# Will this change to a Trainium2 kernel pass its check?

The kernel runs 3 model parts in a row (dcn, ernie, nllbd) on the 8 cores of one Trainium2 chip. It is written with Tile and Bass and kept as a source tree under src/, which a build step joins into one file. The check builds it, runs it in the instruction-level simulator with the race detector on, and compares the outputs with a reference. The source before the change passes.

## The change

~~~diff
--- a/src/common/exchange.py
+++ b/src/common/exchange.py
@@ -4,7 +4,7 @@
 from concourse.replica_groups import PhysicalAddress, logical_to_physical_core_id
 from src.common.dims import CORES, GROUPS
 POOL = mybir.EngineType.Pool
-FIXED, RATE = 3.0, 0.15e6
+FIXED, RATE = 4.0, 0.11e6
 AHEAD = 2.0
 ALL_ENGINES = 16
 def address(arm, rank: int):
@@ -58,13 +58,13 @@
         self._broadcast(name, src, fill, repeat=pattern, sizes=sizes)
     def scatter(self, name: str, src, pattern: str, sizes=None, fill: bool = False) -> None:
         self._broadcast(name, src, fill, rearrange=pattern, sizes=sizes)
-    def landed(self, name: str, share: float = 0.0):
+    def landed(self, name: str, goal=None):
         while name not in self.arrival:
             self.send_deferred()
             assert name in self.arrival or not self.kit.long_done, f"{name} is never sent"
             if name not in self.arrival:
-                yield 0.0, 1.0, 0.0
-        yield from self.kit.clock.until(self.arrival[name], share)
+                yield 0.0, 1.0, None
+        yield 0.0, max(0.0, self.arrival[name] - self.kit.clock.now), goal
     def swap_pairs(self, name: str, pieces: list) -> None:
         out, sem = self.landings[name], self.sem[name]
         for arm in self.kit.tc.SwitchCoreId([POOL]):
--- a/src/common/mm.py
+++ b/src/common/mm.py
@@ -2,6 +2,7 @@
 CYCLE = 1 / 1950
 LEAST = 0.026
 WARM_BANK = 5
+SLOW = 0.2
 def busy(count: int, columns: int) -> float:
     return count * max(LEAST, columns * CYCLE)
 def accumulate(nc, out, pairs, first: bool = True, last: bool = True):
@@ -33,7 +34,7 @@
     return accumulate(nc, ps, pairs)
 def warm(kit, microseconds: float) -> None:
     some, n = kit.sb("warm"), 256
-    count = int(microseconds / busy(1, n))
+    count = int(microseconds / SLOW)
     if count > 0:
         ps = kit.arena.bank(WARM_BANK, (P, n), F32, "ps_warm")
         accumulate(kit.nc, ps[:], [(some[:, :P], some[:])] * count)
--- a/src/common/weave.py
+++ b/src/common/weave.py
@@ -1,39 +1,72 @@
+LIGHT, MEDIUM, HEAVY = range(3)
 class Clock:
     def __init__(self):
         self.now = 0.0
-    def until(self, when: float, share: float = 0.0):
-        yield 0.0, max(0.0, when - self.now), share
 REST = 1.0
-LEAST = 1.8
+LEAST = 0.8
 class Fill:
     def __init__(self, clock: Clock, chain, after_unit):
-        self.clock, self.chain, self.after_unit, self.light, self.ready = clock, chain, after_unit, False, 0.0
+        self.clock, self.chain, self.after_unit, self.weight, self.ready = clock, chain, after_unit, HEAVY, 0.0
+        self.units: dict[str, int] = {}
+        self.stage, self.finished = "", set()
         self.in_light = False
-    def spend(self, budget: float, end: float, only_light: bool) -> None:
-        self.in_light = only_light
-        while budget > 0.0 and self.ready < max(end, self.clock.now + 0.1) and not (only_light and not self.light):
-            self.clock.now = max(self.clock.now, self.ready)
-            unit = next(self.chain, None)
-            self.after_unit()
-            if unit is None:
-                return
-            busy, gap, *network = unit
-            if network:
-                self.ready = self.clock.now + gap
-            else:
-                budget -= busy + gap
-                self.clock.now += busy + gap
+        self.done = False
+    def enter(self, stage: str, weight: int) -> None:
+        self.stage, self.weight, self.units[stage] = stage, weight, 0
+    def finish(self, stage: str) -> None:
+        self.finished.add(stage)
+        self.weight = LIGHT
+    def _unit(self) -> float:
+        self.clock.now = max(self.clock.now, self.ready)
+        unit = next(self.chain, None)
+        self.after_unit()
+        if unit is None:
+            self.done = True
+            return 0.0
+        if self.stage:
+            self.units[self.stage] += 1
+        busy, gap, *network = unit
+        if network:
+            self.ready = self.clock.now + gap
+            return 0.0
+        self.clock.now += busy + gap
+        return busy + gap
+    def spend(self, budget: float, weight: int) -> None:
+        self.in_light = True
+        end = self.clock.now + budget
+        while not self.done and self.clock.now < end - 0.2 and self.ready < end and self.weight <= weight:
+            self._unit()
+    def reach(self, goal) -> None:
+        stage, units = goal if isinstance(goal, tuple) else (goal, 1e9)
+        self.in_light = False
+        while not self.done and not (stage in self.finished or self.units.get(stage, 0) >= units):
+            self._unit()
 def weave(clock: Clock, long, fill: Fill, warm, between, at_end) -> None:
-    for busy, gap, *share in long:
+    for busy, gap, *goal in long:
         clock.now += busy
         between()
         end = clock.now + gap
-        if share:
-            fill.spend(abs(share[0]), end, share[0] < 0.0)
+        if goal:
+            if goal[0]:
+                fill.reach(goal[0])
         elif gap >= LEAST:
-            fill.spend(gap, end, True)
+            fill.spend(gap, MEDIUM)
         warm(end - clock.now - REST)
         clock.now = max(clock.now, end)
     at_end()
-    fill.spend(1e9, 1e9, False)
+    fill.reach("all of it")
+def beside(main, side, room: float = 0.0):
+    gap = 0.0
+    for busy, more, *_ in main:
+        yield busy, 0.0
+        gap += more + room
+        while gap > 0.3:
+            unit = next(side, None)
+            if unit is None:
+                yield 0.0, gap
+                break
+            yield unit[0], 0.0
+            gap -= unit[0]
+        gap = min(gap, 0.3) if gap > 0 else gap
+    yield from side
 
--- a/src/ernie/mlp.py
+++ b/src/ernie/mlp.py
@@ -3,7 +3,7 @@
 from src.ernie import shares
 from src.ernie.config import HIDDEN
 KH = HIDDEN // P
-def up(kit, ring, c):
+def up(kit, ring, c, beside=None):
     nc, wg, wu, hid = kit.nc, kit.sb("ernie.wg"), kit.sb("ernie.wu"), kit.sb(f"ernie.hidT.{c.name}")
     every, n = kit.sb(f"ernie.h2T.all.{c.name}"), c.tokens
     pending: list = []
@@ -16,6 +16,8 @@
         while pending and (all_of_them or not c.fills or not kit.fill.in_light or len(pending) > 1):
             multiply(*pending.pop(0))
     for m in range(KH):
+        if beside and m:
+            yield 0.0, 0.0, beside(m)
         ps = ring.next((P, 2, n if 2 * n <= HALF else HALF), F32)[:, :, :n]
         for i, w in enumerate((wg, wu)):
             pairs = [(w[:, k, m * P : (m + 1) * P], every[:, :, k, :]) for k in range(KD)]
--- a/src/plan.py
+++ b/src/plan.py
@@ -6,19 +6,19 @@
 from src.nllbd import plan as nllbd
 LONG = [
     ("dcn.in", 0, 8), ("dcn.c0", 8, 13), ("dcn.d1", 12, 22), ("dcn.d2", 21, 36), ("dcn.c1", 25, 36),
-    ("dcn.d3", 35, 40), ("dcn.c2", 39, 52), ("ernie.norm", 51, 59), ("nllbd.mem", 56, 66), ("ernie.qkv.a", 63, 71),
-    ("ernie.attn.a", 68, 74), ("ernie.o.a", 71, 81), ("ernie.x1.a", 78, 90), ("ernie.up.a", 87, 95),
-    ("ernie.down.a", 92, 105), ("ernie.out.a", 102, 107), ("nllbd.in", 104, 119), ("nllbd.qkv", 116, 121),
-    ("nllbd.attn", 118, 131), ("nllbd.o", 128, 136), ("nllbd.cq", 133, 142), ("nllbd.cattn", 139, 152),
-    ("nllbd.co", 149, 157), ("nllbd.up", 154, 174), ("nllbd.down", 171, 176), ("nllbd.out", 173, 214),
-    ("end", 213, 214),
+    ("dcn.d3", 35, 40), ("dcn.c2", 39, 52), ("ernie.norm", 51, 59), ("nllbd.mem", 56, 65), ("ernie.qkv.a", 62, 70),
+    ("ernie.attn.a", 67, 70), ("nllbd.ckv", 67, 74), ("ernie.o.a", 71, 81), ("ernie.x1.a", 78, 90),
+    ("ernie.up.a", 87, 97), ("ernie.down.a", 94, 108), ("ernie.out.a", 105, 110), ("nllbd.in", 107, 120),
+    ("nllbd.qkv", 117, 122), ("nllbd.attn", 119, 137), ("nllbd.o", 134, 142), ("nllbd.cq", 139, 148),
+    ("nllbd.cattn", 145, 156), ("nllbd.co", 153, 161), ("nllbd.up", 158, 178), ("nllbd.down", 175, 180),
+    ("nllbd.out", 177, 212), ("end", 211, 212),
 ]
 FILL = [
-    ("ernie.qkv.e", 72, 77), ("ernie.attn.e", 74, 80), ("ernie.qkv.b", 77, 89), ("ernie.attn.b", 86, 102),
-    ("ernie.o.b", 99, 107), ("nllbd.ckv", 104, 110), ("ernie.qkv.c", 107, 127), ("ernie.x1.b", 124, 146),
-    ("ernie.attn.c", 143, 165), ("ernie.o.c", 162, 167), ("ernie.up.b", 164, 180), ("ernie.down.b", 177, 184),
-    ("ernie.x1.c", 181, 193), ("ernie.out.b", 190, 196), ("ernie.up.c", 193, 204), ("ernie.down.c", 201, 214),
-    ("ernie.out.c", 211, 216), ("end.fill", 213, 214),
+    ("ernie.qkv.e", 72, 77), ("ernie.attn.e", 74, 81), ("ernie.qkv.b", 78, 91), ("ernie.attn.b", 88, 105),
+    ("ernie.o.b", 102, 103), ("ernie.qkv.c", 88, 133), ("ernie.x1.b", 130, 131), ("ernie.attn.c", 107, 131),
+    ("ernie.o.c", 128, 161), ("ernie.up.b", 158, 173), ("ernie.down.b", 170, 171), ("ernie.x1.c", 149, 193),
+    ("ernie.out.b", 190, 191), ("ernie.up.c", 177, 196), ("ernie.down.c", 193, 211), ("ernie.out.c", 208, 214),
+    ("end.fill", 211, 212),
 ]
 STAGES = [Stage(*s) for s in LONG] + [Stage(*s, fills=True) for s in FILL]
 FIRST, LAST = "dcn.in", "end"
--- a/src/schedule.py
+++ b/src/schedule.py
@@ -4,7 +4,7 @@
 from src.common.kit import Kit
 from src.common.mm import warm
 from src.common.vectors import Vectors
-from src.common.weave import Fill, weave
+from src.common.weave import HEAVY, LIGHT, MEDIUM, Fill, beside, weave
 from src.dcn import cross, deep, pairs, tail
 from src.dcn import enter as dcn_enter
 from src.ernie import attention, mlp, oproj, qkv, rope
@@ -17,7 +17,7 @@
 from src.nllbd import mlp as nllbd_mlp
 OUTPUTS = {"out0": (4, SHARE), "out1.a": (1, SHARE // 2), "out1.e": (1, SHARE // 2), "out1.b": (1, SHARE), "out1.c": (1, SHARE)}
 EXCHANGES = {
-    "ernie.hT.all.a": (9.0, 12.0), "ernie.osum.in.a": (5.5, 4.5), "ernie.h2T.all.a": (5.5, 7.0), "ernie.part.in.a": (5.5, 3.5),
+    "ernie.hT.all.a": (8.0, 12.0), "ernie.osum.in.a": (5.5, 4.5), "ernie.h2T.all.a": (5.5, 7.0), "ernie.part.in.a": (5.5, 3.5),
     "nllbd.in": (4.0, 14.0), "nllbd.mix.own": (4.0, 18.0), "nllbd.mix.cross": (4.0, 14.0), "nllbd.hid.all": (9.0, 3.0),
 }
 def run(tc, ins, outs) -> None:
@@ -97,76 +97,81 @@
     yield 2.0, 0.0
     yield from stage("nllbd.mem", memory.turned(kit, kit.ring(0, 4)))
     yield from landed("ernie.hT.all.a")
+    ckv = memory.products(kit, kit.ring(0, 4))
     yield from stage("ernie.qkv.a", qkv.run(kit, kit.ring(4, 4), QUERIES["a"]))
-    yield from stage("ernie.attn.a", attention.attend(kit, "a", (0,), kit.ring(4, 2), kit.ring(6, 1), kit.ring(7, 1)))
+    attention_a = attention.attend(kit, "a", (0,), kit.ring(4, 2), kit.ring(6, 1), kit.ring(7, 1))
+    kit.enter("nllbd.ckv")
+    yield from stage("ernie.attn.a", beside(attention_a, ckv))
     yield from stage("ernie.o.a", oproj.run(kit, high, A))
-    yield from landed("ernie.osum.in.a", 5.5)
+    yield from landed("ernie.osum.in.a", "ernie.attn.e")
     yield from stage("ernie.x1.a", oproj.norm(kit, high, A))
-    yield from landed("ernie.h2T.all.a", 6.0)
+    yield from landed("ernie.h2T.all.a", "ernie.qkv.b")
     kit.vec.turn("nllbd.norms", high)
-    yield from stage("ernie.up.a", mlp.up(kit, high, A))
+    yield from stage("ernie.up.a", mlp.up(kit, high, A, beside=lambda m: ("ernie.attn.b", 4 * m)))
     yield from stage("ernie.down.a", mlp.down(kit, high, A))
     y0.own()
-    yield from landed("ernie.part.in.a", 8.0)
+    yield from landed("ernie.part.in.a", "ernie.o.b")
     yield from stage("ernie.out.a", ernie_leave.run(kit, high, A))
     yield from stage("nllbd.in", nllbd_enter.send(kit))
-    yield from landed("nllbd.in", 6.0)
+    yield from landed("nllbd.in", ("ernie.attn.c", 5))
     nllbd_enter.begin(kit)
     yield 0.0, 1.5
     yield from narrow.norm(kit, high, kit.sb("nllbd.in"), "a", parts=2)
     yield from stage("nllbd.qkv", narrow.qkv(kit, high))
     yield from stage("nllbd.attn", attend.own(kit, high))
-    yield from landed("nllbd.mix.own", 7.0)
+    yield from landed("nllbd.mix.own", "ernie.x1.b")
     yield from stage("nllbd.o", residual.run(kit, high, "o", kit.sb("nllbd.in")))
     yield from stage("nllbd.cq", narrow.norm(kit, high, kit.sb("nllbd.x"), "c"))
     yield from narrow.cross_q(kit, high)
     yield from stage("nllbd.cattn", attend.cross(kit, high))
-    yield from landed("nllbd.mix.cross", 6.0)
+    yield from landed("nllbd.mix.cross", "ernie.x1.c")
     yield from stage("nllbd.co", residual.run(kit, high, "co", kit.sb("nllbd.x")))
     yield from stage("nllbd.up", narrow.norm(kit, high, kit.sb("nllbd.x"), "m"))
     yield from nllbd_mlp.up(kit, high)
     y0.finish()
     y1a.own()
     y1a.finish()
-    yield from landed("nllbd.hid.all", 10.0)
+    yield from landed("nllbd.hid.all", "ernie.down.b")
     yield from stage("nllbd.down", nllbd_mlp.down(kit, high))
     yield from stage("nllbd.out", nllbd_leave.send(kit))
 def filling_chain(kit):
     low, most, landed = kit.ring(0, 4), kit.ring(0, 5), kit.net.landed
-    def stage(name: str, chain, light: bool = False):
-        kit.fill.light = light
+    def stage(name: str, chain, weight: int = HEAVY):
+        kit.fill.enter(name, weight)
         yield 0.0, 0.0
         kit.enter(name)
         yield from chain
-    low_attention = kit.ring(0, 4), kit.ring(4, 1), kit.ring(5, 1)
-    yield from stage("ernie.qkv.e", qkv.run(kit, low, QUERIES["e"]))
-    yield from stage("ernie.attn.e", attention.attend(kit, "e", (1,), *low_attention))
+        kit.fill.finish(name)
+        yield 0.0, 0.0
+    yield from stage("ernie.qkv.e", qkv.run(kit, low, QUERIES["e"]), MEDIUM)
+    yield from stage("ernie.attn.e", attention.attend(kit, "e", (1,), kit.ring(0, 4), kit.ring(4, 1), kit.ring(5, 1)))
     yield from landed("ernie.hT.all.b")
-    yield from stage("ernie.qkv.b", qkv.run(kit, low, QUERIES["b"]))
-    yield from stage("ernie.attn.b", attention.attend(kit, "b", (2, 3), *low_attention))
-    yield from stage("ernie.o.b", oproj.run(kit, most, B))
-    yield from stage("nllbd.ckv", memory.products(kit, low), light=True)
+    yield from stage("ernie.qkv.b", qkv.run(kit, low, QUERIES["b"]), MEDIUM)
     yield from landed("ernie.hT.all.c")
-    yield from stage("ernie.qkv.c", qkv.run(kit, low, QUERIES["c"]))
+    attention_b = attention.attend(kit, "b", (2, 3), kit.ring(0, 2), kit.ring(2, 1), kit.ring(3, 1))
+    kit.enter("ernie.qkv.c")
+    yield from stage("ernie.attn.b", beside(attention_b, qkv.run(kit, kit.ring(4, 2), QUERIES["c"])))
+    yield from stage("ernie.o.b", oproj.run(kit, most, B), MEDIUM)
+    attention_c = attention.attend(kit, "c", (4, 5), kit.ring(0, 4), kit.ring(4, 1), kit.ring(5, 1))
+    yield from stage("ernie.attn.c", attention_c)
+    yield from stage("ernie.o.c", oproj.run(kit, most, C), MEDIUM)
     yield from landed("ernie.osum.in.b")
     yield from stage("ernie.x1.b", oproj.norm(kit, most, B))
-    yield from stage("ernie.attn.c", attention.attend(kit, "c", (4, 5), *low_attention))
-    yield from stage("ernie.o.c", oproj.run(kit, most, C))
-    yield from landed("ernie.h2T.all.b")
-    yield from stage("ernie.up.b", mlp.up(kit, most, B), light=True)
-    yield from stage("ernie.down.b", mlp.down(kit, most, B), light=True)
     yield from landed("ernie.osum.in.c")
     yield from stage("ernie.x1.c", oproj.norm(kit, most, C))
+    yield from landed("ernie.h2T.all.b")
+    yield from stage("ernie.up.b", mlp.up(kit, most, B), LIGHT)
+    yield from stage("ernie.down.b", mlp.down(kit, most, B), LIGHT)
+    yield from landed("ernie.h2T.all.c")
+    yield from stage("ernie.up.c", mlp.up(kit, most, C), LIGHT)
     yield from landed("ernie.part.in.b")
-    yield from stage("ernie.out.b", ernie_leave.run(kit, most, B))
+    yield from stage("ernie.out.b", ernie_leave.run(kit, most, B), MEDIUM)
     for name in ("out1.e", "out1.b"):
         kit.outputs[name].send()
         kit.outputs[name].own()
-    yield from landed("ernie.h2T.all.c")
-    yield from stage("ernie.up.c", mlp.up(kit, most, C), light=True)
-    yield from stage("ernie.down.c", mlp.down(kit, most, C), light=True)
+    yield from stage("ernie.down.c", mlp.down(kit, most, C), LIGHT)
     for name in ("out1.e", "out1.b"):
         kit.outputs[name].finish()
     yield from landed("ernie.part.in.c")
-    yield from stage("ernie.out.c", ernie_leave.run(kit, most, C))
+    yield from stage("ernie.out.c", ernie_leave.run(kit, most, C), MEDIUM)
 
~~~

## Review

The change moves stage windows in src/plan.py, reorders the filling chain in src/schedule.py and interleaves attention with other chains through beside. The places where memory, banks and orders are set have to be found among the files of src/. Which files are there?

~~~text
$ wc -l src/*
    1 src/NAME
  206 src/build.py
   92 src/common/arena.py
   44 src/common/consts.py
   21 src/common/dims.py
   89 src/common/exchange.py
   39 src/common/kit.py
   39 src/common/mm.py
   45 src/common/norms.py
   31 src/common/outputs.py
   25 src/common/pipeline.py
   20 src/common/softmax.py
   50 src/common/stream.py
   57 src/common/vectors.py
   38 src/common/weave.py
    6 src/dcn/config.py
   39 src/dcn/cross.py
   52 src/dcn/deep.py
   24 src/dcn/enter.py
   17 src/dcn/pairs.py
   65 src/dcn/plan.py
   43 src/dcn/tail.py
   59 src/ernie/attention.py
   48 src/ernie/config.py
   35 src/ernie/enter.py
   17 src/ernie/leave.py
   31 src/ernie/mlp.py
   23 src/ernie/oproj.py
   89 src/ernie/plan.py
   42 src/ernie/qkv.py
   34 src/ernie/rope.py
   21 src/ernie/shares.py
   19 src/main.py
   34 src/nllbd/attend.py
    9 src/nllbd/config.py
    8 src/nllbd/enter.py
    8 src/nllbd/leave.py
   24 src/nllbd/memory.py
   21 src/nllbd/mlp.py
   22 src/nllbd/narrow.py
   61 src/nllbd/plan.py
   16 src/nllbd/residual.py
   43 src/plan.py
  171 src/schedule.py
 1878 total
~~~

The listing shows 44 files, 43 of them Python, with src/common/arena.py at 92 lines beside src/plan.py at 43. The stage windows in src/plan.py move, so memory placement comes first. How does src/common/arena.py turn windows into SBUF offsets and PSUM banks?

~~~text
$ cat -n src/common/arena.py | sed -n '1,80p'
1	from dataclasses import dataclass
2	from src.common.dims import BANK, BANKS, P, size_of
3	ALIGN = 32
4	MARGINS = ((16.0, 20.0), (12.0, 15.0), (8.0, 15.0), (5.0, 12.0), (1.0, 10.0))
5	@dataclass(frozen=True)
6	class Stage:
7	    name: str
8	    start: float
9	    end: float
10	    fills: bool = False
11	@dataclass(frozen=True)
12	class Slot:
13	    name: str
14	    shape: tuple
15	    dtype: object
16	    born: str
17	    dies: str
18	    copies: int = 1
19	    @property
20	    def stride(self) -> int:
21	        n = size_of(self.dtype)
22	        for d in self.shape[1:]:
23	            n *= d
24	        return -(-n // ALIGN) * ALIGN
25	    @property
26	    def nbytes(self) -> int:
27	        return self.stride * self.copies
28	def place(slots: list[Slot], stages: list[Stage], margins=MARGINS[-1]) -> tuple[dict[str, int], int]:
29	    near, far = margins
30	    at = {s.name: (i, s) for i, s in enumerate(stages)}
31	    life = {}
32	    for s in slots:
33	        (a, born), (b, dies) = at[s.born], at[s.dies]
34	        assert s.name not in life and born.start <= dies.end, s.name
35	        life[s.name] = (a, born, b, dies)
36	    def before(x, y) -> bool:
37	        (_, _, end, dies), (start, born, _, _) = x, y
38	        if dies.fills == born.fills:
39	            return end < start and dies.end + near <= born.start
40	        return dies.end + far <= born.start
41	    def apart(x, y) -> bool:
42	        return before(x, y) or before(y, x)
43	    done: list[tuple[int, int, tuple]] = []
44	    offsets = {}
45	    for slot in sorted(slots, key=lambda s: (-s.nbytes, life[s.name][0], life[s.name][2])):
46	        mine = life[slot.name]
47	        busy = sorted((lo, hi) for lo, hi, other in done if not apart(mine, other))
48	        start = 0
49	        for lo, hi in busy:
50	            if start + slot.nbytes <= lo:
51	                break
52	            start = max(start, hi)
53	        offsets[slot.name] = start
54	        done.append((start, start + slot.nbytes, mine))
55	    return offsets, max(hi for _, hi, _ in done)
56	class Ring:
57	    def __init__(self, arena: "Arena", first: int, count: int):
58	        assert first + count <= BANKS
59	        self.arena, self.first, self.count, self.turn = arena, first, count, 0
60	    def next(self, shape, dtype, name: str = "ps"):
61	        nbytes = size_of(dtype)
62	        for d in shape[1:]:
63	            nbytes *= d
64	        wide = -(-nbytes // BANK)
65	        if self.turn % self.count + wide > self.count:
66	            self.turn = 0
67	        bank = self.first + self.turn % self.count
68	        self.turn = (self.turn + wide) % self.count
69	        return self.arena.bank(bank, shape, dtype, name)
70	class Arena:
71	    def __init__(self, sbuf, psum, slots: list[Slot], stages: list[Stage], limit: int):
72	        self.sbuf, self.psum = sbuf, psum
73	        self.slots = {s.name: s for s in slots}
74	        for margins in MARGINS:
75	            self.offsets, self.total = place(slots, stages, margins)
76	            if self.total <= limit:
77	                break
78	        assert self.total <= limit, f"the plan takes {self.total} bytes of a partition, {limit} are there"
79	        self.tiles: dict[tuple[str, int], object] = {}
80	    def sb(self, name: str, copy: int = 0):
~~~

Lines 36 to 41 show when slots may share bytes: one stage window ends a margin before the other starts, with list order required inside one chain. The order of emission matters as well. In src/schedule.py, in which order do the setup, the long chain and the fill chain run before the change?

~~~text
$ cat -n src/schedule.py | sed -n '17,96p'
17	from src.nllbd import mlp as nllbd_mlp
18	OUTPUTS = {"out0": (4, SHARE), "out1.a": (1, SHARE // 2), "out1.e": (1, SHARE // 2), "out1.b": (1, SHARE), "out1.c": (1, SHARE)}
19	EXCHANGES = {
20	    "ernie.hT.all.a": (9.0, 12.0), "ernie.osum.in.a": (5.5, 4.5), "ernie.h2T.all.a": (5.5, 7.0), "ernie.part.in.a": (5.5, 3.5),
21	    "nllbd.in": (4.0, 14.0), "nllbd.mix.own": (4.0, 18.0), "nllbd.mix.cross": (4.0, 14.0), "nllbd.hid.all": (9.0, 3.0),
22	}
23	def run(tc, ins, outs) -> None:
24	    with tc.sbuf_pool(name="sbuf", bufs=1) as sbuf, tc.psum_pool(name="psum", bufs=1) as psum, tc.manual_schedule():
25	        kit = Kit(tc, ins, outs, sbuf, psum, plan.STAGES, plan.slots(), plan.loads())
26	        kit.vec = Vectors(kit, plan.GROUPS)
27	        landings = {name: kit.sb(name)[:] for name in plan.LANDINGS}
28	        landings |= {name: outputs.landing(kit, name, *sizes) for name, sizes in OUTPUTS.items()}
29	        with exchange.opened(kit, landings) as kit.net:
30	            dcn(kit)
31	            kit.fill = Fill(kit.clock, filling_chain(kit), kit.net.send_deferred)
32	            kit.exchanges = EXCHANGES
33	            weave(kit.clock, long_chain(kit), kit.fill, lambda us: warm(kit, us), kit.net.send_deferred, kit.end_long)
34	            kit.enter("end.fill")
35	            kit.outputs["out1.c"].send()
36	            kit.outputs["out1.c"].own()
37	            nllbd_leave.finish(kit)
38	            kit.outputs["out1.c"].finish(fence=True)
39	        kit.enter("end")
40	        print("LOG", kit.clock.now, [(n, round(t, 1)) for n, t in kit.log])
41	def make_outputs(kit) -> dict:
42	    y0, ya, yb, yc = (kit.sb(name) for name in ("dcn.y", "ernie.y.a", "ernie.y.b", "ernie.y.c"))
43	    half, out = SHARE // 2, lambda name, *args, **more: outputs.Output(kit, name, *args, **more)
44	    every = [
45	        out("out0", y0[:], 0, 0, blocks=4, pieces=4),
46	        out("out1.a", ya[:], 1, 0, part=(1, 2)),
47	        out("out1.e", yb[:half, :], 1, 0, part=(0, 2)),
48	        out("out1.b", yb[half:, :], 1, 1),
49	        out("out1.c", yc[:], 1, 2),
50	    ]
51	    return {o.name: o for o in every}
52	def dcn(kit) -> None:
53	    consts.make(kit)
54	    dcn_enter.load(kit)
55	    kit.enter("dcn.in")
56	    warm(kit, 5.0)
57	    turns = kit.ring(2, 4)
58	    dcn_enter.turned(kit, turns, 0)
59	    kit.enter("dcn.c0")
60	    tiles = cross.start(kit, kit.ring(0, 2))
61	    dcn_enter.turned(kit, turns, 1)
62	    dcn_enter.own_channels(kit)
63	    kit.vec.turn("dcn.cols", kit.ring(6, 1))
64	    cross.run(kit, 0, tiles)
65	    kit.enter("dcn.d1")
66	    deep.first(kit, kit.ring(2, 4))
67	    kit.enter("dcn.d2")
68	    sums = deep.start_second(kit, kit.ring(2, 2))
69	    kit.enter("dcn.c1")
70	    cross.run(kit, 1, pairs.banks(kit.ring(0, 2), 4))
71	    deep.second(kit, sums)
72	    kit.enter("dcn.d3")
73	    sums = deep.last(kit, kit.ring(4, 4))
74	    kit.enter("dcn.c2")
75	    tail.cross(kit, kit.ring(0, 4))
76	    tail.norm(kit)
77	    rope.double(kit)
78	    warm(kit, 3.0)
79	    kit.vec.turn("ernie.cols", kit.ring(3, 1))
80	    tail.finish(kit, sums)
81	def long_chain(kit):
82	    high, landed = kit.ring(6, 2), kit.net.landed
83	    kit.outputs = make_outputs(kit)
84	    y0, y1a = kit.outputs["out0"], kit.outputs["out1.a"]
85	    kit.hooks = {
86	        "ernie.osum.in.a": [lambda: ernie_enter.gather(kit, 2)],
87	        "ernie.h2T.all.a": [lambda: y0.send(1)],
88	        "nllbd.in": [lambda: y0.send(1)],
89	        "nllbd.mix.own": [lambda: y0.send(2), lambda: y1a.send(1)],
90	    }
91	    def stage(name: str, chain):
92	        kit.enter(name)
93	        yield from chain
94	    yield from stage("ernie.norm", ernie_enter.run(kit, kit.ring(0, 4)))
95	    rope.tables(kit, kit.ring(2, 2))
96	    kit.vec.turn("nllbd.turned", kit.ring(7, 1))
~~~

schedule.py lines 24 to 38 wrap the chains in manual_schedule and run dcn before weave. The placement rule in arena.py lines 36 to 41 rests on the birth and death stage of each slot. Which birth and death stages do the slots of src/ernie/plan.py carry, above all those of x1.b, attn.c, o.c, x1.c and up.b, which the change reorders?

~~~text
$ cat -n src/ernie/plan.py | sed -n '10,89p'
10	def query_slots(q) -> list[Slot]:
11	    at = lambda name: f"ernie.{name}.{q.name}"
12	    n = WIDE if q.keys else CORES * q.share
13	    return [
14	        Slot(at("raw"), (P, n), BF16, at("qkv"), at("qkv"), copies=3),
15	        Slot(at("rope"), (P, n), BF16, at("qkv"), at("qkv"), copies=4),
16	        *([Slot(at("vT"), (P, n), BF16, at("qkv"), at("qkv"))] if q.keys else []),
17	    ]
18	def attention_slots(name: str, keys: int) -> list[Slot]:
19	    at = lambda part: f"ernie.{part}.{name}"
20	    return [
21	        Slot(at("p"), (P, 1, keys * P), BF16, at("attn"), at("attn"), copies=3),
22	        Slot(at("pT"), (P, keys, HEADS, P), BF16, at("attn"), at("attn"), copies=2),
23	        Slot(at("sm"), (P, 3, 1), F32, at("attn"), at("attn"), copies=4),
24	    ]
25	def chunk_slots(c) -> list[Slot]:
26	    at = lambda name: f"ernie.{name}.{c.name}"
27	    first_mix = {"a": "ernie.attn.a", "b": "ernie.attn.e", "c": "ernie.attn.c"}[c.name]
28	    return [
29	        Slot(at("mix"), (P, HEADS, CORES, c.share), BF16, first_mix, at("o")),
30	        Slot(at("osum"), (P, CORES, KD, c.share), BF16, at("o"), at("x1")),
31	        Slot(at("x1T"), (P, KD, c.share), F32, at("x1"), at("out")),
32	        Slot(at("x1g"), (P, KD, c.share), F32, at("x1"), at("x1")),
33	        Slot(at("sq"), (P, KD, c.share), BF16, at("x1"), at("x1")),
34	        Slot(at("ms"), (c.share, 1), F32, at("x1"), at("x1")),
35	        Slot(at("diag"), (c.share, c.share), F32, at("x1"), at("x1")),
36	        Slot(at("h2T"), (P, KD, c.share), BF16, at("x1"), at("up")),
37	        Slot(at("th"), (P, c.tokens), F32, at("up"), at("up"), copies=2),
38	        Slot(at("act"), (P, c.tokens), F32, at("up"), at("up"), copies=2),
39	        Slot(at("hidT"), (P, KH, c.tokens), BF16, at("up"), at("down")),
40	        Slot(at("part"), (P, CORES, KD, c.share), BF16, at("down"), at("out")),
41	        Slot(at("yT"), (P, KD, c.share), BF16, at("out"), at("out")),
42	        Slot(at("y"), (c.share, D), BF16, at("out"), "end" if c is A else "end.fill"),
43	    ]
44	def landings(born: str) -> list[Slot]:
45	    out = [Slot(f"ernie.hT.all.{name}", (P, CORES, KD, SHARE), BF16, born, f"ernie.qkv.{last}") for name, last in zip("abc", "ebc")]
46	    for c in CHUNKS:
47	        at = lambda name: f"ernie.{name}.{c.name}"
48	        out += [
49	            Slot(at("osum.in"), (P, CORES, KD, c.share), BF16, born, at("x1")),
50	            Slot(at("h2T.all"), (P, CORES, KD, c.share), BF16, born, at("up")),
51	            Slot(at("part.in"), (P, CORES, KD, c.share), BF16, born, at("out")),
52	        ]
53	    return out
54	def slots() -> list[Slot]:
55	    qkv, attn = "ernie.qkv.c", "ernie.attn.c"
56	    out = [slot for q in QUERIES.values() for slot in query_slots(q)] + [slot for c in CHUNKS for slot in chunk_slots(c)]
57	    out += [slot for name, keys in (("a", 2), ("e", 2), ("b", 4), ("c", BLOCKS)) for slot in attention_slots(name, keys)]
58	    return out + [
59	        *(Slot(f"ernie.hT.{name}", (P, KD, SHARE), BF16, "ernie.norm", "ernie.attn.a") for name in "abc"[:PARTS]),
60	        Slot("ernie.wq", (P, KD, HEADS * P), BF16, "dcn.in", qkv),
61	        Slot("ernie.wk", (P, KD, P), BF16, "dcn.in", qkv),
62	        Slot("ernie.wv", (P, KD, P), BF16, "dcn.in", qkv),
63	        Slot("ernie.wo", (P, HEADS, D), BF16, "dcn.c2", f"ernie.o.{C.name}"),
64	        Slot("ernie.wg", (P, KD, HIDDEN), BF16, "ernie.norm", f"ernie.up.{C.name}"),
65	        Slot("ernie.wu", (P, KD, HIDDEN), BF16, "ernie.norm", f"ernie.up.{C.name}"),
66	        Slot("ernie.wd", (P, KH, D), BF16, "dcn.c2", f"ernie.down.{C.name}"),
67	        Slot("ernie.cs", (P, 2, BLOCKS, 64), BF16, "dcn.in", "ernie.norm"),
68	        Slot("ernie.cs2", (P, 2, BLOCKS, 64, 2), BF16, "dcn.c2", "ernie.norm"),
69	        Slot("ernie.cosT", (P, TOKENS), BF16, "ernie.norm", qkv),
70	        Slot("ernie.sinT", (P, TOKENS), BF16, "ernie.norm", qkv),
71	        Slot("ernie.y0T", (P, KD, MINE), BF16, "ernie.norm", f"ernie.x1.{C.name}"),
72	        Slot("ernie.y0g", (P, KD, MINE), F32, "ernie.norm", "ernie.norm"),
73	        Slot("ernie.junk", (P, HALF), BF16, "dcn.c2", "dcn.c2", copies=2),
74	        Slot("ernie.ss", (P, 2), F32, "dcn.c2", "ernie.norm"),
75	        Slot("ernie.diag", (P, MINE), F32, "ernie.norm", "ernie.norm"),
76	        Slot("ernie.qT", (P, HEADS, TOKENS), BF16, "ernie.qkv.a", attn),
77	        Slot("ernie.kT", (P, TOKENS), BF16, "ernie.qkv.a", attn),
78	        Slot("ernie.v", (P, BLOCKS, P), BF16, "ernie.qkv.a", attn),
79	    ]
80	def loads():
81	    heads = [blocks("ernie.wk", "ernie_w_k", KD, 0, P), blocks("ernie.wq", "ernie_w_q", KD, 0, HEADS * P), blocks("ernie.wv", "ernie_w_v", KD, 0, P)]
82	    return {
83	        "cols": [g.load() for g in GROUPS],
84	        "rope": [rope.load()],
85	        "heads": heads,
86	        "out": [blocks("ernie.wo", "ernie_w_o", HEADS, 0, D)],
87	        "up": [blocks("ernie.wg", "ernie_w_gate", KD, 0, HIDDEN), blocks("ernie.wu", "ernie_w_up", KD, 0, HIDDEN)],
88	        "down": [blocks("ernie.wd", "ernie_w_down", KH, 0, D)],
89	    }
~~~

The order of the chains must be compared with arrivals and semaphores. How do the exchanges of src/common/exchange.py send and defer?

~~~text
$ cat -n src/common/exchange.py | sed -n '10,89p'
10	def address(arm, rank: int):
11	    logical = arm.logical - arm.logical % CORES + rank
12	    return PhysicalAddress.from_phys(logical_to_physical_core_id(logical, arm.node_id_4), node_id=arm.node_id_4)
13	def target(arm, rank: int) -> dict:
14	    pa = address(arm, rank)
15	    return {"pid": pa.pnc, "routing_id": pa.rid, "dma_engine_mask": get_dma_mask_from_physical(arm.pa.phys, pa.phys)}
16	def incoming(arm, rank: int) -> int:
17	    return get_dma_mask_from_physical(address(arm, rank).phys, arm.pa.phys).bit_count()
18	class Exchange:
19	    def __init__(self, kit, cc, landings: dict):
20	        self.kit, self.cc, self.landings = kit, cc, landings
21	        self.sem = dict(zip(landings, cc.sems, strict=True))
22	        self.arrival: dict[str, float] = {}
23	        self.rings_free = 0.0
24	        self.next_send = 0.0
25	        self.deferred: list = []
26	    def _touch(self, name: str):
27	        some = self.landings[name]
28	        while len(some.shape) > 2:
29	            some = some[:, 0]
30	        return self.kit.nc.gpsimd.tensor_copy(out=self.kit.sb("fence")[:1, :1], in_=some[:1, :1])
31	    def send_deferred(self) -> None:
32	        kit, now = self.kit, self.kit.clock.now
33	        while self.deferred and (kit.long_done or now < self.next_send - AHEAD):
34	            name, src, form = self.deferred.pop(0)
35	            self._send(name, src, form)
36	    def _send(self, name: str, src, form: dict) -> None:
37	        out, sem = self.landings[name], self.sem[name]
38	        inc = self.cc.remote_dma_broadcast_einops(out, src, remote_sem=sem, **form)
39	        self.cc.wait_inc(sem, inc, acquire=[out])
40	        start = max(self.kit.clock.now, self.rings_free)
41	        self.rings_free = start + out.nbytes() / RATE
42	        self.arrival[name] = self.rings_free + FIXED
43	    def _broadcast(self, name: str, src, fill: bool, **form) -> None:
44	        if fill:
45	            self.deferred.append((name, src, form))
46	            self.send_deferred()
47	            return
48	        self._send(name, src, form)
49	        if name in self.kit.exchanges:
50	            took, until = self.kit.exchanges[name]
51	            self.arrival[name] = self.kit.clock.now + took
52	            self.next_send = self.arrival[name] + until
53	            self.kit.event(name, self._touch(name))
54	            for send in self.kit.hooks.get(name, []):
55	                send()
56	            self.send_deferred()
57	    def gather(self, name: str, src, pattern: str, sizes=None, fill: bool = False) -> None:
58	        self._broadcast(name, src, fill, repeat=pattern, sizes=sizes)
59	    def scatter(self, name: str, src, pattern: str, sizes=None, fill: bool = False) -> None:
60	        self._broadcast(name, src, fill, rearrange=pattern, sizes=sizes)
61	    def landed(self, name: str, share: float = 0.0):
62	        while name not in self.arrival:
63	            self.send_deferred()
64	            assert name in self.arrival or not self.kit.long_done, f"{name} is never sent"
65	            if name not in self.arrival:
66	                yield 0.0, 1.0, 0.0
67	        yield from self.kit.clock.until(self.arrival[name], share)
68	    def swap_pairs(self, name: str, pieces: list) -> None:
69	        out, sem = self.landings[name], self.sem[name]
70	        for arm in self.kit.tc.SwitchCoreId([POOL]):
71	            for piece, src in pieces:
72	                self.cc.remote_dma(piece(out), src, remote_sem=sem, **target(arm, arm.logical % CORES ^ 1))
73	        self.cc.wait_inc(sem, ALL_ENGINES * len(pieces), acquire=[out])
74	    def to_first(self, name: str, piece, src) -> None:
75	        sem = self.sem[name]
76	        for arm in self.kit.tc.SwitchCoreId([POOL]):
77	            rank = arm.logical % CORES
78	            if rank:
79	                self.cc.remote_dma(piece(rank), src, remote_sem=sem, **target(arm, 0))
80	        self.rings_free = max(self.kit.clock.now, self.rings_free) + (CORES - 1) * src.nbytes() / RATE
81	    def end_first(self, name: str, pieces: int) -> None:
82	        out, sem = self.landings[name], self.sem[name]
83	        for arm in self.kit.tc.SwitchCoreId([POOL]):
84	            if arm.logical % CORES == 0:
85	                self.cc.wait_inc(sem, pieces * sum(incoming(arm, r) for r in range(1, CORES)), acquire=[out])
86	@contextmanager
87	def opened(kit, landings: dict):
88	    with kit.tc.collective(replica_groups=GROUPS, shared_outs=list(landings.values()), sems=len(landings)) as cc:
89	        yield Exchange(kit, cc, landings)
~~~

Attention is now interleaved with nllbd.ckv and ernie.qkv.c through beside. Which tiles and bank rings does src/ernie/attention.py hold across its yields?

~~~text
$ cat -n src/ernie/attention.py | sed -n '1,59p'
1	from src.common.dims import BF16, F32, HALF, P, spans
2	from src.common.mm import busy, turn
3	from src.common.softmax import divide, peak, powers
4	from src.ernie.config import HEADS, home, keys_of
5	ONE = slice(0, 1)
6	def scores(kit, ps, head: int, block: int) -> None:
7	    nc, width, masks, kT = kit.nc, keys_of(block) * P, kit.sb("masks"), kit.sb("ernie.kT")
8	    q = kit.sb("ernie.qT")[:, head, block * P : (block + 1) * P]
9	    mask = (masks[:, 0::2, :], masks[:, 1:3, :])[block] if block < 2 else masks[:, 0, :]
10	    masked = slice(width - (2 * P if block < 2 else P), width)
11	    nc.tensor.matmul(ps[:, masked], lhsT=kit.sb("ident")[:], rhs=mask, start=True, stop=False)
12	    nc.tensor.matmul(ps[:, masked], lhsT=q, rhs=kT[:, masked], start=False, stop=True)
13	    for a, n in spans(masked.start, HALF):
14	        nc.tensor.matmul(ps[:, a : a + n], lhsT=q, rhs=kT[:, a : a + n], start=True, stop=True)
15	def attend(kit, name: str, blocks, for_scores, for_turns, for_mix):
16	    nc, v = kit.nc, kit.sb("ernie.v")
17	    tile = lambda part, i: kit.sb(f"ernie.{part}.{name}", i)
18	    def begin(i: int, block: int, head: int):
19	        width = keys_of(block) * P
20	        ps = for_scores.next((P, 1, width), F32)
21	        scores(kit, ps[:, 0, :], head, block)
22	        probs, stats = tile("p", i)[:, :, :width], tile("sm", i)
23	        peak(kit, ps, stats, ONE)
24	        powers(kit, ps, probs, stats, 0)
25	        return i, block, head, probs
26	    def turned(i: int, block: int, head: int, probs) -> None:
27	        divide(kit, probs, tile("sm", i), ONE)
28	        n = keys_of(block)
29	        back = for_turns.next((P, n, P), BF16)
30	        for k in range(n):
31	            turn(kit, back[:, k, :], probs[:, 0, k * P : (k + 1) * P], P)
32	        copy = nc.scalar.copy if head == 0 or block > 1 else nc.vector.tensor_copy
33	        copy(out=tile("pT", block)[:, :n, head, :], in_=back[:])
34	    def mixed(block: int) -> None:
35	        pT, n = tile("pT", block), keys_of(block)
36	        chunk, cores, cols = home(block)
37	        ps = for_mix.next((P, HEADS, P), F32)
38	        for k in range(n):
39	            nc.tensor.matmul(ps[:], lhsT=v[:, k, :], rhs=pT[:, k, :, :], start=k == 0, stop=k == n - 1)
40	        out = kit.sb(f"ernie.mix.{chunk.name}")[:, :, cores, cols]
41	        nc.vector.tensor_copy(out=out, in_=ps[:].rearrange("p h (s q) -> p h s q", s=cores.stop - cores.start))
42	    before, to_mix = None, None
43	    units = [(block, head) for block in blocks for head in range(HEADS)]
44	    for i, unit in enumerate([*units, None]):
45	        this = begin(i, *unit) if unit else None
46	        if unit:
47	            yield busy(keys_of(unit[0]) + 1, P), 0.0 if i != 1 else 0.6
48	        if before:
49	            yield 0.0, 0.5
50	            turned(*before)
51	            yield busy(keys_of(before[1]), P), 0.0
52	        if to_mix is not None:
53	            mixed(to_mix)
54	            yield busy(2 * keys_of(to_mix), P), 0.0
55	        to_mix = before[1] if before and before[2] == HEADS - 1 else None
56	        before = this
57	    yield 0.0, 0.4
58	    mixed(to_mix)
59	    yield busy(2 * keys_of(to_mix), P), 0.0
~~~

Attention lines 18 to 41 show every PSUM tile of one step used up before the next yield; mm.py's diff context sets WARM_BANK to 5, and qkv.c now gets ring(4, 2), thus banks 4 and 5. Does src/ernie/qkv.py keep a bank tile live across a yield?

~~~text
$ cat -n src/ernie/qkv.py | sed -n '1,42p'
1	from src.common.dims import ACT, BF16, CORES, F32, KD, P, SHARE
2	from src.common.mm import busy, in_units, turn
3	from src.ernie import rope
4	from src.ernie.config import HEADS, SCALE
5	def run(kit, ring, q):
6	    nc, wq, v, every = kit.nc, kit.sb("ernie.wq"), kit.sb("ernie.v"), kit.sb(f"ernie.hT.all.{'abc'[q.part]}")
7	    qT, kT, wide = kit.sb("ernie.qT"), kit.sb("ernie.kT"), SHARE * CORES
8	    all_cols = slice(q.part * wide, (q.part + 1) * wide)
9	    def of_keys(k: int):
10	        tokens = every[:, :, k, :]
11	        return tokens.rearrange("p r (e u) -> p e r u", e=2) if q.part == 0 else tokens
12	    def project(weight, rhs, n: int):
13	        ps = ring.next((P, n), F32)
14	        yield from in_units(nc, ps[:], [(weight[:, k, :], rhs(k)) for k in range(KD)], n)
15	        return ps
16	    finish = None
17	    of_queries = lambda k: every[:, :, k, q.start : q.start + q.share]
18	    heads = [(wq[:, :, m * P : (m + 1) * P], of_queries, q.cols, qT[:, m, q.cols], SCALE) for m in range(HEADS)]
19	    keys = [(kit.sb("ernie.wk")[:], of_keys, all_cols, kT[:, all_cols], 1.0)]
20	    for i, (weight, rhs, cols, out, scale) in enumerate(keys * q.keys + heads):
21	        n = cols.stop - cols.start
22	        ps = yield from project(weight, rhs, n)
23	        raw = kit.sb(f"ernie.raw.{q.name}", i)[:, :n]
24	        nc.scalar.activation(out=raw, in_=ps[:], func=ACT.Copy, scale=scale)
25	        if finish:
26	            finish()
27	        finish = rope.turn_pairs(kit, ring, raw, out, cols, q.name, 2 * i)
28	    if not q.keys:
29	        yield 0.0, 0.4
30	        finish()
31	        yield busy(2, CORES * q.share), 0.3
32	        return
33	    vT = kit.sb(f"ernie.vT.{q.name}")
34	    ps = yield from project(kit.sb("ernie.wv")[:], of_keys, wide)
35	    nc.scalar.copy(out=vT[:], in_=ps[:])
36	    finish()
37	    yield busy(6, wide), 0.3
38	    back = ring.next((P, 2, P), BF16)
39	    for j in range(2):
40	        turn(kit, back[:, j, :], vT[:, j * P : (j + 1) * P], P)
41	    nc.vector.tensor_copy(out=v[:, 2 * q.part : 2 * q.part + 2, :], in_=back[:])
42	    yield busy(2, P), 0.5
~~~

The up function gains yields with a goal of attention units, and it keeps a pending list. Which tiles and banks does the unchanged rest of src/ernie/mlp.py keep open at those yields?

~~~text
$ cat -n src/ernie/mlp.py | sed -n '1,31p'
1	from src.common.dims import ACT, ALU, F32, HALF, KD, P
2	from src.common.mm import in_units
3	from src.ernie import shares
4	from src.ernie.config import HIDDEN
5	KH = HIDDEN // P
6	def up(kit, ring, c):
7	    nc, wg, wu, hid = kit.nc, kit.sb("ernie.wg"), kit.sb("ernie.wu"), kit.sb(f"ernie.hidT.{c.name}")
8	    every, n = kit.sb(f"ernie.h2T.all.{c.name}"), c.tokens
9	    pending: list = []
10	    def multiply(m: int, ps) -> None:
11	        th, act = kit.sb(f"ernie.th.{c.name}", m)[:, :n], kit.sb(f"ernie.act.{c.name}", m)[:, :n]
12	        nc.scalar.activation(out=th, in_=ps[:, 0, :], func=ACT.Tanh, scale=0.5)
13	        nc.vector.scalar_tensor_tensor(out=act, in0=th, scalar=1.0, in1=ps[:, 0, :], op0=ALU.add, op1=ALU.mult)
14	        nc.vector.scalar_tensor_tensor(out=hid[:, m, :], in0=act, scalar=0.5, in1=ps[:, 1, :], op0=ALU.mult, op1=ALU.mult)
15	    def settle(all_of_them: bool = False) -> None:
16	        while pending and (all_of_them or not c.fills or not kit.fill.in_light or len(pending) > 1):
17	            multiply(*pending.pop(0))
18	    for m in range(KH):
19	        ps = ring.next((P, 2, n if 2 * n <= HALF else HALF), F32)[:, :, :n]
20	        for i, w in enumerate((wg, wu)):
21	            pairs = [(w[:, k, m * P : (m + 1) * P], every[:, :, k, :]) for k in range(KD)]
22	            for unit in in_units(nc, ps[:, i, :], pairs, n):
23	                yield unit
24	                settle()
25	        pending.append((m, ps))
26	        settle()
27	    settle(True)
28	    yield 0.0, 1.5
29	def down(kit, ring, c):
30	    wd, hid = kit.sb("ernie.wd"), kit.sb(f"ernie.hidT.{c.name}")
31	    yield from shares.scatter(kit, ring, c, "part", [(lambda n, m=m: wd[:, m, n * P : (n + 1) * P], hid[:, m, :]) for m in range(KH)])
~~~

Hazards: bank 5 between warm and qkv.c on ring(4, 2); slots whose windows no longer match the run order; SBUF total. The plan lines show o.c at 128 before x1.b's end at 131, so those two do not share. The projection in qkv.py line 14 runs through in_units, and warm draws bank 5 of the arena. What unit lengths does in_units yield, and when does warm take its bank in src/common/mm.py?

~~~text
$ cat -n src/common/mm.py | sed -n '1,39p'
1	from src.common.dims import F32, HALF, P
2	CYCLE = 1 / 1950
3	LEAST = 0.026
4	WARM_BANK = 5
5	def busy(count: int, columns: int) -> float:
6	    return count * max(LEAST, columns * CYCLE)
7	def accumulate(nc, out, pairs, first: bool = True, last: bool = True):
8	    done, pairs = [], list(pairs)
9	    for i, (lhsT, rhs) in enumerate(pairs):
10	        done.append(nc.tensor.matmul(out, lhsT=lhsT, rhs=rhs, start=first and i == 0, stop=last and i == len(pairs) - 1))
11	    return done[0]
12	def in_units(nc, out, pairs, columns: int, unit: float = 0.9):
13	    pairs = list(pairs)
14	    step = max(1, round(unit / busy(1, columns)))
15	    for a in range(0, len(pairs), step):
16	        part = pairs[a : a + step]
17	        accumulate(nc, out, part, a == 0, a + step >= len(pairs))
18	        yield busy(len(part), columns), 0.0
19	def turn(kit, ps, src, rows: int) -> None:
20	    kit.nc.tensor.transpose(out=ps, in_=src, identity=kit.sb("ident")[:rows, :rows])
21	def channel_major(kit, ring, weight, k_tiles: int, n_tiles: int, rhs, tokens: int, evict, per_bank: int = 0) -> None:
22	    per_bank = per_bank or max(1, HALF // tokens)
23	    for n0 in range(0, n_tiles, per_bank):
24	        ps = ring.next((P, per_bank, tokens), F32)
25	        for n in range(n0, min(n0 + per_bank, n_tiles)):
26	            accumulate(kit.nc, ps[:, n - n0, :], [(weight(k, n), rhs(k)) for k in range(k_tiles)])
27	        for n in range(n0, min(n0 + per_bank, n_tiles)):
28	            evict(n, ps[:, n - n0, :])
29	def token_major(kit, ps, lhsT, k_tiles: int, weight, rows=()):
30	    nc, ones = kit.nc, kit.sb("ones")
31	    tokens = ps.shape[0]
32	    pairs = [(ones[:1, :tokens], row) for row in rows] + [(lhsT(k), weight(k)) for k in range(k_tiles)]
33	    return accumulate(nc, ps, pairs)
34	def warm(kit, microseconds: float) -> None:
35	    some, n = kit.sb("warm"), 256
36	    count = int(microseconds / busy(1, n))
37	    if count > 0:
38	        ps = kit.arena.bank(WARM_BANK, (P, n), F32, "ps_warm")
39	        accumulate(kit.nc, ps[:], [(some[:, :P], some[:])] * count)
~~~

qkv.py line 22 yields with the projection unread; ring(4, 2) puts the first key projection in bank 4 and the first head projection in bank 5. in_units steps by 0.9 over busy(1, 256), thus 7 matmuls. What is KD in src/common/dims.py?

~~~text
$ cat -n src/common/dims.py | sed -n '1,21p'
1	from concourse import mybir
2	P = 128
3	CORES = 8
4	GROUPS = [list(range(CORES))]
5	SHARE = 32
6	WIDE_BLOCK = CORES * SHARE
7	D = 1024
8	KD = D // P
9	BANK = 2048
10	BANKS = 8
11	HALF = 512
12	BF16 = mybir.dt.bfloat16
13	F32 = mybir.dt.float32
14	ACT = mybir.ActivationFunctionType
15	ALU = mybir.AluOpType
16	AXIS = mybir.AxisListType
17	ALL_AXES = ("core_a", "core_b", "hbm")
18	def size_of(dtype) -> int:
19	    return mybir.dt.size(dtype)
20	def spans(total: int, step: int) -> list[tuple[int, int]]:
21	    return [(a, min(step, total - a)) for a in range(0, total, step)]
~~~

KD is 8, so a key projection is 7 matmuls and then 1. Whether warm falls between depends on where the fill chain pauses. Which gaps does shares.scatter in src/ernie/shares.py yield in down.a, before the wait on ernie.part.in.a?

~~~text
$ cat -n src/ernie/shares.py | sed -n '1,21p'
1	from src.common.dims import CORES, F32, HALF, KD, P
2	from src.common.mm import accumulate, busy, in_units
3	def scatter(kit, ring, c, name: str, terms) -> None:
4	    nc, out = kit.nc, kit.sb(f"ernie.{name}.{c.name}")
5	    per_bank = HALF // c.tokens
6	    step = min(2, per_bank)
7	    for n0 in range(0, KD, per_bank):
8	        ps = ring.next((P, per_bank, c.tokens), F32)
9	        for n in range(n0, n0 + per_bank):
10	            accumulate(nc, ps[:, n - n0, :], [(weight(n), rhs) for weight, rhs in terms])
11	        for n in range(n0, n0 + per_bank, step):
12	            copy = nc.vector.tensor_copy if n // step % 2 else nc.scalar.copy
13	            part = ps[:, n - n0 : n - n0 + step, :].rearrange("p n (s c) -> p n s c", s=CORES)
14	            copy(out=out[:, :, n : n + step, :].rearrange("p s n c -> p n s c"), in_=part)
15	        yield busy(len(terms) * per_bank, c.tokens), 0.0
16	    kit.net.scatter(f"ernie.{name}.in.{c.name}", out[:], "R p S n t -> S p R n t", fill=c.fills)
17	def total(kit, ring, c, name: str):
18	    landed = kit.sb(f"ernie.{name}.in.{c.name}")
19	    ps = ring.next((P, KD, c.share), F32)
20	    yield from in_units(kit.nc, ps[:], [(kit.sb("ident")[:], landed[:, r, :, :]) for r in range(CORES)], KD * c.share)
21	    return ps
~~~

shares.py yields no gap in scatter. By count, the goal of 8 units stops attn.b before any bank 5 tile of qkv.c. The hT slots die at attn.a, now 70, and o.a starts at 71. Does src/ernie/enter.py read hT.c in gather?

~~~text
$ cat -n src/ernie/enter.py | sed -n '1,35p'
1	from src.common.dims import ALU, BF16, D, KD, P, SHARE
2	from src.common.mm import busy
3	from src.common.norms import root, spread
4	from src.ernie.config import EPS, MINE, PARTS
5	def run(kit, ring):
6	    nc, y, yT, ss = kit.nc, kit.sb("dcn.y"), kit.sb("ernie.y0T"), kit.sb("ernie.ss")
7	    for half in range(2):
8	        ps = ring.next((P, 4, MINE), BF16)
9	        for i in range(4):
10	            k = half * 4 + i
11	            nc.tensor.transpose(out=ps[:, i, :], in_=y[:, k * P : (k + 1) * P], identity=kit.sb("perm")[:])
12	        copy = nc.vector.tensor_copy if half else nc.scalar.copy
13	        copy(out=yT[:, half * 4 : half * 4 + 4, :], in_=ps[:])
14	    nc.vector.tensor_tensor(out=ss[:, 0:1], in0=ss[:, 0:1], in1=ss[:, 1:2], op=ALU.add)
15	    nc.vector.tensor_scalar(out=ss[:, 0:1], in0=ss[:, 0:1], scalar1=1.0 / D, scalar2=EPS, op0=ALU.mult, op1=ALU.add)
16	    root(kit, ss[:, 0:1], P)
17	    gained = kit.sb("ernie.y0g")
18	    for cols in (slice(0, SHARE), slice(SHARE, MINE)):
19	        over = kit.vec.cols("ernie_g_a", KD, cols.stop - cols.start)
20	        nc.vector.tensor_tensor(out=gained[:, :, cols], in0=yT[:, :, cols], in1=over, op=ALU.mult)
21	        if cols.start == 0:
22	            yield busy(8, P), 1.0
23	            rstd = yield from spread(kit, ring, ss[:, 0:1], kit.sb("ernie.diag")[:], kit.sb("perm32")[:])
24	            times_rstd(kit, rstd, 0)
25	            gather(kit, 0)
26	    for part in range(1, PARTS):
27	        times_rstd(kit, rstd, part)
28	    gather(kit, 1)
29	def times_rstd(kit, rstd, part: int) -> None:
30	    cols = slice(part * SHARE, (part + 1) * SHARE)
31	    over = rstd[:, cols].unsqueeze(1).broadcast_to([P, KD, SHARE])
32	    kit.nc.vector.tensor_tensor(out=kit.sb(f"ernie.hT.{'abc'[part]}")[:], in0=kit.sb("ernie.y0g")[:, :, cols], in1=over, op=ALU.mult)
33	def gather(kit, part: int) -> None:
34	    name = "abc"[part]
35	    kit.net.gather(f"ernie.hT.all.{name}", kit.sb(f"ernie.hT.{name}")[:], "R p k t -> S p R k t", fill=part > 0)
~~~

enter.py line 35 defers parts 1 and 2, and the hook of schedule.py line 86 sends hT.c after osum.in.a, so hT.c is read behind ernie.o.a while the new plan ends it at 70. Open points are the exact SBUF margin and its effect on hT.c. Does the changed kernel pass the check?

## Verdict

1. The change reorders the fill chain, weaves qkv.c into attn.b and nllbd.ckv into attn.a, and moves the stage windows.
2. Bank 5: qkv.c on ring(4, 2) can hold bank 5 across a yield (qkv.py 14 and 22), and warm writes bank 5. The goal of 8 units counts the stage entry, six yields of attention and one of qkv.c. That one is the first key unit, 7 of 8 matmuls, in bank 4, so the 1.5 gap at the end of mlp.up finds bank 5 free. shares.py yields no gap in scatter, and the goal ernie.o.b then finishes qkv.c. Closed.
3. Fill windows: o.b ends at 103, after qkv.c's start at 88; x1.b ends at 131, after the starts of attn.c at 107 and o.c at 128; up.b and down.b end at 173 and 171, after x1.c's start at 149; and out.b ends at 191, after up.c's start at 177, so the pairs out of list order share no bytes (arena.py 39). Closed.
4. ernie.hT.c dies at attn.a, now 70, but the hook reads it after o.a. With margin 1, osum.a (born at 71) could take its bytes; with margin 5 or more it cannot. By estimate a larger margin fits. Open, the heaviest risk, weighed as unlikely.
5. The total is likely below the limit, also estimated. Outcome: likely passes.

Forecast: passes.

## The check

~~~text
tile_stack_dcn_ernie_nllbd.py: 42 modules, 1756 lines
Relative error of output 0 in the simulator: 3.301e-03
Relative error of output 1 in the simulator: 4.540e-03
Relative error of output 2 in the simulator: 5.549e-03
1 passed
~~~

## What the pass rests on

The check passed with relative errors between 3.301e-03 and 5.549e-03. One choice to test is the goal of 4 * m units, which by the count leaves no tile of qkv.c in bank 5 when warm draws it. Does the build still order the kernel when the pause comes two units later, after the head projection has opened bank 5?

The goal ("ernie.attn.b", 4 * m) pauses the fill chain at 8 units, with the open key projection of qkv.c in bank 4. With 5 * m the pause is at 10 units: two more units of qkv.c end the key and issue 7 of 8 matmuls of the first head into bank 5. The gap of 1.5 at the end of mlp.up then draws warm on bank 5. Warm must wait for the old tile's last use, but its eighth matmul stands behind warm in the written order of PE, so the build should deadlock.

~~~diff
--- a/src/schedule.py
+++ b/src/schedule.py
@@ -107,7 +107,7 @@
     yield from stage("ernie.x1.a", oproj.norm(kit, high, A))
     yield from landed("ernie.h2T.all.a", "ernie.qkv.b")
     kit.vec.turn("nllbd.norms", high)
-    yield from stage("ernie.up.a", mlp.up(kit, high, A, beside=lambda m: ("ernie.attn.b", 4 * m)))
+    yield from stage("ernie.up.a", mlp.up(kit, high, A, beside=lambda m: ("ernie.attn.b", 5 * m)))
     yield from stage("ernie.down.a", mlp.down(kit, high, A))
     y0.own()
     yield from landed("ernie.part.in.a", "ernie.o.b")
~~~

Tile's scheduler should then report at the build that the warm tile ps_warm in bank 5 waits for a slot. The simulator should not start.

~~~text
tile_stack_dcn_ernie_nllbd.py: 42 modules, 1756 lines
E   concourse.bass_interp.DeadlockException: Deadlock detected!
E   Tile ps_warm_5008 (needed by I-5009, InstMatmult from src/common/mm.py:11) is waiting for a slot of tag 'offset=10240 bytes=2048 bufs=1 align_bytes=32' of pool 'psum' (bufs=1); all of that tag's slots are held by ps_4980.
E   If the tiles on a line above must be live at the same time, raise bufs= for their tag or give some of them another tag.
E   If tiles on the same bytes must be live at the same time, give one of them other bytes, for example with offset= or a larger ring window.
Core 0 deadlocked waiting for tile slot ps_warm_5008 (space=PSUM, bytes=262144, tag=Some("offset=10240 bytes=2048 bufs=1 align_bytes=32_psum_98")) in I-5009
(cores stuck: [0]; every core's waits and its program are in check.log)
1 failed
~~~

## Why

In src/schedule.py the goal of 4 * m units pauses ernie.attn.b, woven with ernie.qkv.c, by count at 8 units. The open key projection then lies in bank 4 of ring(4, 2), and bank 5, which warm in src/common/mm.py draws at the gap of 1.5 ending mlp.up, is free; the check passed. With 5 * m the build deadlocked: ps_warm_5008 waited for offset 10240, bank 5, held by ps_4980. By count ps_4980 is the first head projection of qkv.c, whose eighth matmul is written after warm inside manual_schedule; the message names no stage. The runs do not isolate the SBUF placement, including ernie.hT.c. In these runs, by count, the build passed where warm found no unfinished fill-chain projection in bank 5, and deadlocked where it found one.

Read before the verdict: src/common/arena.py:1-80, src/schedule.py:17-96, src/ernie/plan.py:10-89, src/common/exchange.py:10-89, src/ernie/attention.py:1-59, src/ernie/qkv.py:1-42, src/ernie/mlp.py:1-31, src/common/mm.py:1-39, src/common/dims.py:1-21, src/ernie/shares.py:1-21, src/ernie/enter.py:1-35.
